# Will this change to a Trainium2 kernel pass its check?

The kernel runs 3 model parts in a row (fnetl, yuan, dsdec) on the 8 cores of one Trainium2 chip. It is written with Tile and Bass and kept as a source tree under src/, which a build step joins into one file. The check builds it, runs it in the instruction-level simulator with the race detector on, and compares the outputs with a reference. The source before the change passes.

## The change

~~~diff
--- a/src/common/arena.py
+++ b/src/common/arena.py
@@ -1,3 +1,4 @@
+import math
 from dataclasses import dataclass
 from concourse import mybir
 SBUF_BYTES = 212_800
@@ -18,9 +19,9 @@
         for d in self.shape[1:]:
             n *= d
         return -(-n // ALIGN) * ALIGN
-def place(bufs):
+def fit(bufs):
     placed = []
-    for b in sorted((b for b in bufs if not b.on), key=lambda b: (b.born, -(b.dies - b.born), -b.bytes)):
+    for b in bufs:
         rivals = sorted((o for o in placed if o.born <= b.dies and b.born <= o.dies), key=lambda o: o.offset)
         at = 0
         for o in rivals:
@@ -28,9 +29,22 @@
                 break
             at = max(at, o.offset + o.bytes)
         b.offset = at
-        assert at + b.bytes <= SBUF_BYTES, f"{b.name}: {b.bytes} bytes do not fit at step {b.born} (at {at})"
         placed.append(b)
-    return {b.name: b for b in bufs}
+    return max(b.offset + b.bytes for b in placed)
+def place(bufs):
+    own = [b for b in bufs if not b.on]
+    size = [math.sqrt(b.bytes) * (b.dies - b.born + 2) for b in own]
+    best, seed = SBUF_BYTES + 1, 1
+    for attempt in range(400):
+        keys = []
+        for s in size:
+            seed = seed * 1103515245 + 12345 & 0x7FFFFFFF
+            keys.append(s * (1 + attempt / 200 * (seed / 0x7FFFFFFF - 0.5)))
+        used = fit([b for _, b in sorted(zip(keys, own), key=lambda x: (-x[0], x[1].name))])
+        if used <= SBUF_BYTES:
+            return {b.name: b for b in bufs}
+        best = min(best, used)
+    raise AssertionError(f"the buffers do not fit: {best} bytes at best")
 class Arena:
     def __init__(self, pool, bufs):
         self.pool, self.plan, self.live = pool, place(bufs), {}
--- a/src/common/kit.py
+++ b/src/common/kit.py
@@ -8,6 +8,10 @@
         self.ex = None
         self.stream = Stream(self, loads)
         self.evacs = 0
+    def warm(self, us, bank=7):
+        ps = self.ps.take(bank)
+        for _ in range(int(us / 0.22)):
+            self.nc.tensor.matmul(ps[:, :], self.ident[:], self.sb["zeros"][:], start=True, stop=True)
     def evac(self, out, in_, scale=None):
         self.evacs += 1
         if self.evacs % 2:
--- a/src/common/setup.py
+++ b/src/common/setup.py
@@ -9,6 +9,7 @@
     return [
         Buf("ident", (P, P), BF16, 0, end),
         Buf("select", (P, len(TILES), HALF), BF16, 0, STEP["over"]),
+        Buf("zeros", (P, 512), BF16, 0, end),
         Buf("minus_half", (P, 1), F32, 0, end),
         Buf("ones", (P, P), F32, 0, end),
         *(Buf(f"land.{name}", (P, n), BF16, 0, end, landing=True) for name, n in LANDINGS.items()),
@@ -17,13 +18,13 @@
         Buf("mean_of", (CORES, P), F32, 0, end),
     ]
 def clear(k):
+    k.ident = k.sb["ident"]
+    consts.identity(k.nc, k.ident[:])
     for name in ("thin0", "thin1"):
-        k.nc.gpsimd.memset(k.sb["land." + name][:], 0.0)
+        k.nc.vector.memset(k.sb["land." + name][:], 0.0)
 def run(k):
     nc = k.nc
-    ident = k.sb["ident"]
-    consts.identity(nc, ident[:])
-    k.ident = ident
+    nc.gpsimd.memset(k.sb["zeros"][:], 0.0)
     nc.vector.memset(k.sb["minus_half"][:], -0.5)
     nc.vector.memset(k.sb["ones"][:], 1.0)
     nc.vector.memset(k.sb["one_bf"][:], 1.0)
--- a/src/common/stream.py
+++ b/src/common/stream.py
@@ -1,16 +1,29 @@
 from dataclasses import dataclass
+RING = 24
+DMA = 16
 @dataclass
 class Load:
     buf: str
-    dst: object
-    src: object
+    parts: object
     step: int
 class Stream:
     def __init__(self, kit, loads):
-        self.kit, self.loads = kit, list(loads)
+        self.kit, self.loads, self.turn = kit, list(loads), 0
+        self.ring = [kit.tc.alloc_semaphore(f"stream{i}") for i in range(RING)]
     def pump(self, step):
-        nc = self.kit.nc
+        kit, batch = self.kit, []
         while self.loads and self.loads[0].step <= step:
-            load = self.loads.pop(0)
-            nc.sync.dma_start(out=load.dst(self.kit.sb[load.buf]), in_=load.src(self.kit.ins))
+            batch.append(self.loads.pop(0))
+        while batch:
+            now, batch = batch[:RING], batch[RING:]
+            done = {}
+            with kit.tc.tile_critical(name=f"stream_{self.turn}", done=done):
+                for load in now:
+                    sem = self.ring[self.turn % RING]
+                    self.turn += 1
+                    tile = kit.sb[load.buf]
+                    parts = load.parts(tile, kit.ins)
+                    for dst, src in parts:
+                        kit.nc.sync.dma_start(out=dst, in_=src).then_inc(sem, DMA)
+                    done[(sem, DMA * len(parts))] = [tile]
 
--- a/src/common/vectors.py
+++ b/src/common/vectors.py
@@ -45,9 +45,9 @@
         nc.scalar.dma_start(out=vrow[r.row : r.row + r.rows, r.at : r.at + r.cols], in_=src)
 def load_own(k):
     name, n = OWN
-    pid = k.nc.sync.partition_id()
+    pid = k.nc.scalar.partition_id()
     src = k.ins[name][:].rearrange("(k p) -> k p", p=P)
-    k.nc.sync.dma_start(out=k.sb["vecs"][TOTAL - n : TOTAL, :], in_=src[k.bass.ds(pid * n, n), :])
+    k.nc.scalar.dma_start(out=k.sb["vecs"][TOTAL - n : TOTAL, :], in_=src[k.bass.ds(pid * n, n), :])
 def columns(k):
     nc, cols = k.nc, k.sb["cols"]
     ps = k.ps.flip((0, 1))
@@ -82,10 +82,10 @@
         cols = slice(512 * h, 512 * h + 512)
         for i, pick in enumerate((0, 3, 4)):
             spread(k, k.sb["f.bc"][:, i, cols], [(five, pick)], cols, 2 + (3 * h + i) % 4)
-        spread(k, k.sb["f.bias"][:, cols], [(five, 1), (five, 2)], cols, 6 + h)
+        spread(k, k.sb["f.bias"][:, cols], [(five, 1), (five, 2)], cols, 4 + h)
     spread(k, k.sb["y.gm"][:], [(slice(32, 36), 0)], slice(0, 512), 2)
     spread(k, k.sb["d.ga"][:], [(slice(64, 68), 0)], slice(0, 512), 3)
     spread(k, k.sb["d.gm"][:], [(slice(64, 68), 0)], slice(512, 1024), 4)
     spread(k, k.sb["d.gc"][:], [(slice(96, 97), 0)], slice(0, 512), 5)
-    spread(k, k.sb["d.cs"][:].rearrange("b i f -> b (i f)"), [(slice(96, 97), 0)], slice(512, 576), 6)
+    spread(k, k.sb["d.cs"][:].rearrange("b i f -> b (i f)"), [(slice(96, 97), 0)], slice(512, 576), 2)
 
--- a/src/dsdec/plan.py
+++ b/src/dsdec/plan.py
@@ -2,9 +2,9 @@
 from src.common.steps import STEP
 from src.common.stream import Load
 from src.common.types import BF16, CORES, F32, P
+from src.yuan.plan import down_parts, tiles
 from src.dsdec.config import CC, HALF, HEADS, KV, LAT, PAD, ROT, ROW, S, SEQS, SI
 BLOCKS = 3
-TAIL = HALF - 2 * P
 ROWS = SEQS * PAD
 def bufs():
     def b(name, shape, dtype, born, dies, landing=False, on=""):
@@ -68,36 +68,25 @@
     ]
 def loads():
     out = []
-    def load(buf, dst, src, step):
-        out.append(Load("d." + buf, dst, src, STEP[step]))
-    def tiles(name):
-        return lambda ins: ins["dsdec_" + name][:, :].rearrange("(k p) n -> p k n", p=P)
+    def load(buf, parts, step):
+        out.append(Load("d." + buf, parts, STEP[step]))
     def cache(b, step):
         for name in ("lat", "rot"):
-            load(
-                f"{name}{b}",
-                lambda t: t[:],
-                lambda ins, name=name: ins[f"dsdec_{name}_past"][b].rearrange("(p i) c -> p i c", p=P),
-                step,
-            )
-    load("uk", lambda t: t[:], lambda ins: ins["dsdec_w_uk"][:, :, :].rearrange("(k p) h e -> p k (h e)", p=P), "att")
-    load("wq", lambda t: t[:], tiles("w_q"), "att")
-    load("wkv", lambda t: t[:], tiles("w_kv"), "att")
+            past = f"dsdec_{name}_past"
+            load(f"{name}{b}", lambda t, ins, past=past: [(t[:], ins[past][b].rearrange("(p i) c -> p i c", p=P))], step)
+    def heads(name):
+        return lambda t, ins: [(t[:], ins["dsdec_" + name][:, :, :].rearrange("(k p) h e -> p k (h e)", p=P))]
+    def whole(name):
+        return lambda t, ins: [(t[:], tiles(ins["dsdec_" + name][:, :]))]
+    load("uk", heads("w_uk"), "att")
+    load("wq", whole("w_q"), "att")
+    load("wkv", whole("w_kv"), "att")
     cache(0, "o")
     cache(1, "o")
-    load("uv", lambda t: t[:], lambda ins: ins["dsdec_w_uv"][:, :, :].rearrange("(k p) h e -> p k (h e)", p=P), "o")
+    load("uv", heads("w_uv"), "o")
     cache(2, "query")
-    load("wo", lambda t: t[:], tiles("w_o"), "query")
-    for u in range(2):
-        at = u * HALF
-        load(
-            "wd",
-            lambda t, u=u: t[:, u, :2, :],
-            lambda ins, at=at: ins["dsdec_w_down"][at : at + 2 * P, :].rearrange("(b p) n -> p b n", p=P),
-            "gate",
-        )
-        load("wd", lambda t, u=u: t[:TAIL, u, 2, :], lambda ins, at=at: ins["dsdec_w_down"][at + 2 * P : at + HALF, :], "gate")
-    for i, name in enumerate(("w_gate", "w_up")):
-        load("wgu", lambda t, i=i: t[:, :, i, :], tiles(name), "last")
+    load("wo", whole("w_o"), "query")
+    load("wd", lambda t, ins: down_parts(t, ins["dsdec_w_down"], HALF), "gate")
+    load("wgu", lambda t, ins: [(t[:, :, i, :], tiles(ins["dsdec_" + n][:, :])) for i, n in enumerate(("w_gate", "w_up"))], "last")
     return out
 
--- a/src/fnetl/dft.py
+++ b/src/fnetl/dft.py
@@ -4,12 +4,12 @@
     k.nc.vector.memset(k.sb["f.rows"][32:64, :, :], 0.0)
     k.nc.vector.memset(k.sb["f.xres"][32:64, :], 0.0)
 def own_rows(k):
-    pid = k.nc.sync.partition_id()
+    pid = k.nc.scalar.partition_id()
     x = k.ins["fnetl_x"][:, :].rearrange("(r two) d -> two r d", two=2)
     xres = k.sb["f.xres"]
     from_row = k.bass.ds(pid * HALF, HALF)
-    k.nc.sync.dma_start(out=xres[0:HALF, :], in_=x[1, from_row, :])
-    k.nc.sync.dma_start(out=xres[64:ROWS, :], in_=x[0, from_row, :])
+    k.nc.scalar.dma_start(out=xres[0:HALF, :], in_=x[1, from_row, :])
+    k.nc.scalar.dma_start(out=xres[64:ROWS, :], in_=x[0, from_row, :])
 def tables(k):
     nc, rows, tT = k.nc, k.sb["f.rows"], k.sb["f.tT"]
     for i in range(2):
@@ -23,13 +23,13 @@
         else:
             nc.scalar.mul(out, view, -1.0)
 def positions(k):
-    nc, x, tT, aT = k.nc, k.sb["f.x"], k.sb["f.tT"], k.sb["f.aT"]
+    nc, tT, aT = k.nc, k.sb["f.tT"], k.sb["f.aT"]
     ps = [k.ps.take(b, cols=4 * P) for b in range(2, 6)]
     for t in range(TI):
         for d in range(DK):
             out = ps[d // 2][:, (d % 2) * 256 : (d % 2) * 256 + 2 * ROWS]
             first, last = t == 0 and d % 2 == 0, t == TI - 1 and d % 2 == 1
-            nc.tensor.matmul(out, x[:, t, d * P : (d + 1) * P], tT[:, t, :], start=first, stop=last)
+            nc.tensor.matmul(out, k.sb[f"f.x{t}"][:, d * P : (d + 1) * P], tT[:, t, :], start=first, stop=last)
     for h in range(4):
         view = ps[h][:].rearrange("p (d c) -> p d c", d=2)[:, :, : 2 * ROWS]
         k.evac(aT[:, 2 * h : 2 * h + 2, :], view)
@@ -37,12 +37,12 @@
     nc, aT = k.nc, k.sb["f.aT"]
     ps = [k.ps.take(b, rows=ROWS) for b in (6, 7)]
     for d in range(DK):
-        for i, table in enumerate((k.sb["f.cosd"], k.sb["f.sind"])):
+        for i, table in enumerate((k.sb[f"f.cosd{d // 2}"], k.sb[f"f.sind{d // 2}"])):
             for h in range(2):
                 nc.tensor.matmul(
                     ps[h][:, :],
                     aT[:, d, i * ROWS : (i + 1) * ROWS],
-                    table[:, d, h * 512 : (h + 1) * 512],
+                    table[:, d % 2, h * 512 : (h + 1) * 512],
                     start=d == 0 and i == 0,
                     stop=d == DK - 1 and i == 1,
                 )
--- a/src/fnetl/mlp.py
+++ b/src/fnetl/mlp.py
@@ -12,7 +12,7 @@
         ps = k.ps.next(banks)
         for d in range(DK):
             nc.tensor.matmul(ps[:, :TOKENS], w[:, d, m * P : (m + 1) * P], x1T[:, :, d, :], start=d == 0, stop=d == DK - 1)
-        bias = k.cols["fnetl_b_m0up"][:, m : m + 1]
+        bias = k.sb["f.bup"][:, m : m + 1]
         for out, in_ in zip(by_tile(hT[:, m, :]), by_core(ps[:, :TOKENS])):
             nc.scalar.activation(out, in_, ACT.Gelu_apprx_tanh, bias=bias)
         yield 1.1
--- a/src/fnetl/norm1.py
+++ b/src/fnetl/norm1.py
@@ -1,6 +1,6 @@
 from src.common import norms
-from src.common.types import ACT, ALU, P
-from src.fnetl.config import BASE, DK, EPS, HALF, ROWS
+from src.common.types import ALU, P
+from src.fnetl.config import BASE, DK, EPS, HALF, HK, ROWS
 def run(k, mixed):
     nc, v, xhat = k.nc, k.sb["f.v"], k.sb["f.xhat"]
     mean, rstd = norms.added_stats(k, v[:], [m[:, :] for m in mixed], k.sb["f.xres"], k.sb["f.small"][:ROWS, 0:16], EPS)
@@ -8,8 +8,10 @@
     for cols in (slice(0, half), slice(half, 2 * half)):
         nc.vector.tensor_scalar(xhat[:, cols], v[:, cols], mean, rstd, op0=ALU.subtract, op1=ALU.mult)
     ps = turned(k)
+    view = ps[:, : DK * ROWS].rearrange("p (d r) -> p d r", d=DK)
+    for copy, (i, base) in zip((nc.vector.tensor_copy, nc.scalar.copy), enumerate(BASE.values())):
+        copy(k.sb["f.src1"][:, i], view[:, :, base : base + HALF])
     for par in BASE:
-        gained(k, ps, par)
         send(k, par)
     residual(k, mean, rstd)
 def turned(k):
@@ -18,15 +20,21 @@
     for d in range(DK):
         k.nc.tensor.transpose(ps[:, d * ROWS : (d + 1) * ROWS], xhat[:, d * P : (d + 1) * P], k.ident[:ROWS, :ROWS])
     return ps
-def gained(k, ps, par):
-    nc, src = k.nc, k.sb["f.src1"][:, list(BASE).index(par)]
+def fold(k, bank):
+    nc, w, gain = k.nc, k.sb["f.wup"], k.cols["fnetl_g_a0"]
+    bias = k.sb["f.bup"]
+    shift = k.sb["f.shift"]
+    nc.vector.tensor_copy(shift[:], k.cols["fnetl_b_a0"])
+    ps = k.ps.take(bank, cols=HK)
+    for m in range(HK):
+        for d in range(DK):
+            nc.tensor.matmul(ps[:, m : m + 1], w[:, d, m * P : (m + 1) * P], shift[:, d : d + 1], start=d == 0, stop=d == DK - 1)
+    nc.vector.tensor_tensor(bias[:], ps[:, :], k.cols["fnetl_b_m0up"], op=ALU.add)
     for d in range(DK):
-        gain, bias = k.cols["fnetl_g_a0"][:, d : d + 1], k.cols["fnetl_b_a0"][:, d : d + 1]
-        own = ps[:, d * ROWS + BASE[par] : d * ROWS + BASE[par] + HALF]
         if d % 2:
-            nc.scalar.activation(src[:, d, :], own, ACT.Identity, bias=bias, scale=gain)
+            nc.scalar.mul(w[:, d, :], w[:, d, :], gain[:, d : d + 1])
         else:
-            nc.vector.tensor_scalar(src[:, d, :], own, gain, bias, op0=ALU.mult, op1=ALU.add)
+            nc.vector.tensor_scalar_mul(w[:, d, :], w[:, d, :], gain[:, d : d + 1])
 def send(k, par):
     k.ex.gather(k.sb["f.x1T." + par][:], k.sb["f.src1"][:, list(BASE).index(par)], "R p k t -> S p R k t")
 def residual(k, mean, rstd):
--- a/src/fnetl/norm2.py
+++ b/src/fnetl/norm2.py
@@ -21,10 +21,11 @@
 def landings(nc):
     return {par: nc.dram_tensor("f_out_" + par, [8, HALF, D], BF16) for par in BASE}
 def store(k, par):
-    y, landing = k.sb["f.y." + par], k.out_landings[par]
-    k.ex.gather(landing[:, :, :], y[own(par), :], "R q d -> S R q d")
+    k.ex.gather(k.out_landings[par][:, :, :], k.sb["f.y." + par][own(par), :], "R q d -> S R q d")
+def output(k):
     rows = k.outs[0][:, :].rearrange("(r q two) d -> two r q d", q=HALF, two=2)
-    k.nc.sync.dma_start(out=rows[1 if par == "odd" else 0], in_=landing[:, :, :])
+    for par in BASE:
+        k.nc.sync.dma_start(out=rows[1 if par == "odd" else 0], in_=k.out_landings[par][:, :, :])
 def even(k, banks):
     run(k, "even", sums(k, "even", banks))
     yield 1.4
--- a/src/fnetl/plan.py
+++ b/src/fnetl/plan.py
@@ -10,12 +10,11 @@
         return Buf("f." + name, shape, dtype, STEP[born], STEP[dies], on=on)
     out = [
         b("rows", (ROWS, 2, T), BF16, "start", "dft"),
-        b("x", (P, TI, 1024), BF16, "start", "dft"),
+        *(b(f"x{i}", (P, 1024), BF16, "start", "dft") for i in range(TI)),
         b("xres", (ROWS, 1024), BF16, "start", "norm1"),
         b("tT", (P, TI, 2 * ROWS), BF16, "start", "dft"),
         b("aT", (P, DK, 2 * ROWS), BF16, "dft", "dft"),
-        b("cosd", (P, DK, 1024), BF16, "start", "dft"),
-        b("sind", (P, DK, 1024), BF16, "start", "dft"),
+        *(b(f"{n}{i}", (P, 2, 1024), BF16, "start", "dft") for n in ("cosd", "sind") for i in range(DK // 2)),
         b("bc", (ROWS, 3, 1024), BF16, "start", "over"),
         b("bias", (ROWS, 1024), F32, "start", "norm1"),
         b("wup", (P, DK, 512), BF16, "start", "down"),
@@ -25,6 +24,8 @@
         b("res", (ROWS, 1024), F32, "norm1", "over"),
         b("src1", (P, 2, DK, HALF), BF16, "norm1", "down"),
         b("small", (P, 64), F32, "norm1", "over"),
+        b("bup", (P, HK), F32, "dft", "down"),
+        b("shift", (P, DK), BF16, "dft", "norm1"),
         b("over", (P, 200), F32, "norm2", "over"),
         b("diag", (HALF, HALF), F32, "norm2", "over"),
     ]
@@ -42,25 +43,24 @@
     return ap.rearrange("(r two) d -> two r d", two=2)[parity]
 def loads():
     out = []
-    def load(buf, dst, src, step="start"):
-        out.append(Load("f." + buf, dst, src, STEP[step]))
-    for i, table in enumerate(("fnetl_cos_t", "fnetl_sin_t")):
-        for par, base in BASE.items():
-            load(
-                "rows",
-                lambda t, base=base, i=i: t[base : base + HALF, i, :],
-                lambda ins, table=table, par=par: rows_of(ins[table][:, :], 1 if par == "odd" else 0),
-            )
+    def load(buf, parts):
+        out.append(Load("f." + buf, parts, STEP["start"]))
+    def own_tables(t, ins):
+        tables = enumerate((ins["fnetl_cos_t"], ins["fnetl_sin_t"]))
+        return [
+            (t[base : base + HALF, i, :], rows_of(table[:, :], 1 if par == "odd" else 0))
+            for i, table in tables
+            for par, base in BASE.items()
+        ]
+    load("rows", own_tables)
     for i in range(TI):
-        load("x", lambda t, i=i: t[:, i, :], lambda ins, i=i: ins["fnetl_x"][i * P : (i + 1) * P, :])
-    for k in range(0, DK, 2):
+        load(f"x{i}", lambda t, ins, i=i: [(t[:], ins["fnetl_x"][i * P : (i + 1) * P, :])])
+    for i in range(DK // 2):
         for buf, table in (("cosd", "fnetl_cos_d"), ("sind", "fnetl_sin_d")):
-            load(
-                buf,
-                lambda t, k=k: t[:, k : k + 2, :],
-                lambda ins, k=k, table=table: ins[table][k * P : (k + 2) * P, :].rearrange("(k p) e -> p k e", p=P),
-            )
-    load("wup", lambda t: t[:], lambda ins: ins["fnetl_w_m0up"][:, :].rearrange("(k p) n -> p k n", p=P))
-    load("wdn", lambda t: t[:], lambda ins: ins["fnetl_w_m0down"][:, :].rearrange("(k p) n -> p k n", p=P))
+            load(f"{buf}{i}", lambda t, ins, i=i, table=table: [(t[:], tiles(ins[table][2 * i * P : 2 * (i + 1) * P, :]))])
+    load("wup", lambda t, ins: [(t[:], tiles(ins["fnetl_w_m0up"][:, :]))])
+    load("wdn", lambda t, ins: [(t[:], tiles(ins["fnetl_w_m0down"][:, :]))])
     return out
+def tiles(ap):
+    return ap.rearrange("(k p) n -> p k n", p=P)
 
--- a/src/schedule.py
+++ b/src/schedule.py
@@ -18,6 +18,8 @@
         k.bass, k.filler = bass, order.Filler()
         k.out_landings = {**norm2.landings(k.nc), **bulk_mlp.landings(k.nc)}
         landings = k.sb.landings() + [t[:, :, :] for t in k.out_landings.values()]
+        dft.pads(k)
+        k.stream.pump(STEP["start"])
         setup.clear(k)
         with exchange.opened(tc, landings) as k.ex, tc.manual_schedule():
             begin(k)
@@ -25,8 +27,6 @@
             yuan(k)
             dsdec(k)
 def begin(k):
-    dft.pads(k)
-    k.stream.pump(STEP["start"])
     vectors.load(k)
     dft.own_rows(k)
     vectors.load_own(k)
@@ -34,40 +34,43 @@
     dft.tables(k)
     dft.positions(k)
     vectors.columns(k)
+def fnet(k):
+    mixed = dft.features(k)
     vectors.run(k)
-def fnet(k):
-    norm1.run(k, dft.features(k))
+    norm1.fold(k, 2)
+    norm1.run(k, mixed)
     k.stream.pump(STEP["norm1"])
     prepare.masks(k)
     prepare.swap(k)
     cache.pads(k)
     cache.rotation(k)
+    prepare.tables(k, 1)
+    prepare.fold(k)
     order.run(mlp.up(k, "odd", (0, 1, 2, 3)))
+    k.stream.pump(STEP["down"])
     order.run(mlp.down(k, "odd", (0, 1, 2, 3)))
     order.run(mlp.up(k, "even", FILL))
+    parts = norm2.sums(k, "odd", (0, 1))
+    norm2.run(k, "odd", parts)
     k.filler.add("down.even", mlp.down(k, "even", FILL))
-    parts = norm2.sums(k, "odd", (0, 1))
     k.filler.fill(3.5)
-    norm2.run(k, "odd", parts)
     handover.send(k, (2, 3))
     k.filler.finish("down.even")
-    prepare.tables(k, 0)
-    prepare.fold(k)
-    k.filler.add("norm2.even", norm2.even(k, (4, 5)))
-    k.filler.finish("norm2.even")
-    norm2.store(k, "odd")
+    k.warm(3)
 def yuan(k):
-    k.stream.pump(STEP["qkv"])
     qkv.run(k)
     k.stream.pump(STEP["att"])
     attend.last_scores(k, 0)
     scored = attend.bulk_scores(k, (4, 5))
+    k.filler.add("norm2.even", norm2.even(k, (6, 7)))
     attend.last_mix(k, (1, 2))
     thin_path.project(k, 3)
     attend.bulk_softmax(k, scored)
     k.stream.pump(STEP["o"])
     order.run(attend.bulk_mix(k, scored, (6, 7, 4, 5)))
     order.run(bulk_o.project(k, FILL))
+    k.filler.finish("norm2.even")
+    norm2.store(k, "odd")
     x2 = thin_path.attended(k, 0)
     thin_path.mlp(k, x2, (1, 2, 3))
     k.stream.pump(STEP["sum"])
@@ -79,15 +82,14 @@
     thin_path.finish(k, 0)
     query.run(k, (0, 1, 2, 3))
     k.stream.pump(STEP["query"])
-    thin_path.store(k)
     order.run(cache.turn_cache(k, 2, FILL))
     order.run(bulk_mlp.token_norms(k, (4, 5)))
     k.filler.add("gate_up", bulk_mlp.gate_up(k, FILL))
     newtoken.run(k, 3)
     dsdec_attend.queries(k, 0)
     scored = dsdec_attend.scores(k, 1)
+    total = dsdec_attend.soften(k, *scored)
     k.filler.fill(3)
-    total = dsdec_attend.soften(k, *scored)
     dsdec_attend.flip(k, (0, 3))
     dsdec_attend.mix(k, total, 1)
     k.filler.fill(3)
@@ -96,6 +98,8 @@
     k.filler.finish("gate_up")
     k.stream.pump(STEP["gate"])
     k.stream.pump(STEP["last"])
+    norm2.output(k)
+    thin_path.store(k)
     rstd = finish.attended(k, (0, 1, 2))
     k.filler.add("down", bulk_mlp.down(k, FILL))
     k.filler.finish("down")
--- a/src/yuan/plan.py
+++ b/src/yuan/plan.py
@@ -4,16 +4,15 @@
 from src.common.types import BF16, CORES, F32, P
 from src.yuan.config import BULK, DK, HALF, HEADS, SLOT, T, TILES
 BLOCKS = 3
-TAIL = HALF - 2 * P
 def bufs():
     def b(name, shape, dtype, born, dies, landing=False, on=""):
         return Buf("y." + name, shape, dtype, STEP[born], STEP[dies], landing, on)
     return [
         b("w3", (P, DK, 3, 256), BF16, "norm1", "qkv"),
-        b("whigh", (P, DK, 3, 256), BF16, "norm1", "over"),
-        b("tmp", (P, 2, 768), F32, "norm2", "over"),
-        b("cs", (P, 3, 2, P), BF16, "norm1", "over"),
-        b("csT", (P, 2, T), F32, "norm2", "qkv"),
+        b("whigh", (P, DK, 3, 256), BF16, "norm1", "norm1"),
+        b("tmp", (P, 2, 768), F32, "norm1", "norm1"),
+        b("cs", (P, 3, 2, P), BF16, "norm1", "norm1"),
+        b("csT", (P, 2, T), F32, "norm1", "qkv"),
         b("swap", (P, P), BF16, "norm1", "qkv"),
         b("rope", (P, 3, T), F32, "qkv", "o"),
         b("plain", (P, 2, T), BF16, "qkv", "qkv"),
@@ -31,7 +30,7 @@
         b("mixT", (P, HEADS, T), BF16, "att", "o"),
         b("wo", (P, HEADS, 2048), BF16, "norm1", "o"),
         b("wgu", (P, 2 * DK, 2, 2 * HALF), BF16, "norm1", "gate"),
-        b("wd", (P, 2, BLOCKS, 2048), BF16, "qkv", "last"),
+        b("wd", (P, 2, BLOCKS, 2048), BF16, "down", "last"),
         b("gm", (P, 512), BF16, "start", "mlp"),
         b("part1", (P, 512), BF16, "o", "o"),
         b("recv1", (P, CORES, 512), BF16, "start", "mlp", on="land.thin0"),
@@ -66,36 +65,28 @@
     ]
 def loads():
     out = []
-    def load(buf, dst, src, step="norm1"):
-        out.append(Load("y." + buf, dst, src, STEP[step]))
-    def tiles(name, rows=slice(None)):
-        return lambda ins: ins["yuan_" + name][rows, :].rearrange("(k p) n -> p k n", p=P)
-    for buf, half in (("w3", 0), ("whigh", 1)):
-        for i, name in enumerate(("w_q", "w_k", "w_v")):
-            load(buf, lambda t, i=i: t[:, :, i, :], tiles(name, slice(half * 1024, half * 1024 + 1024)))
-    for i, name in enumerate(("cos", "sin")):
-        load(
-            "cs",
-            lambda t, i=i: t[:, :2, i, :64],
-            lambda ins, name=name: ins["yuan_" + name][: 2 * P, :].rearrange("(t p) f -> p t f", p=P),
-        )
-        load("cs", lambda t, i=i: t[: T - 2 * P, 2, i, :64], lambda ins, name=name: ins["yuan_" + name][2 * P :, :])
-    load("wo", lambda t: t[:], tiles("w_o"))
-    for i, name in enumerate(("w_gate", "w_up")):
-        load("wgu", lambda t, i=i: t[:, :, i, :], tiles(name))
+    def load(buf, parts, step="norm1"):
+        out.append(Load("y." + buf, parts, STEP[step]))
+    def qkv(half):
+        rows = slice(half * DK * P, (half + 1) * DK * P)
+        return lambda t, ins: [(t[:, :, i, :], tiles(ins["yuan_" + n][rows, :])) for i, n in enumerate(("w_q", "w_k", "w_v"))]
+    def rotary(t, ins):
+        tables = [(i, ins["yuan_" + n]) for i, n in enumerate(("cos", "sin"))]
+        full = [(t[:, :2, i, :64], table[: 2 * P, :].rearrange("(t p) f -> p t f", p=P)) for i, table in tables]
+        return full + [(t[: T - 2 * P, 2, i, :64], table[2 * P :, :]) for i, table in tables]
+    load("w3", qkv(0))
+    load("whigh", qkv(1))
+    load("cs", rotary)
+    load("wo", lambda t, ins: [(t[:], tiles(ins["yuan_w_o"][:, :]))])
+    load("wgu", lambda t, ins: [(t[:, :, i, :], tiles(ins["yuan_" + n][:, :])) for i, n in enumerate(("w_gate", "w_up"))])
+    load("wd", lambda t, ins: down_parts(t, ins["yuan_w_down"], HALF), "down")
+    return out
+def tiles(ap):
+    return ap.rearrange("(k p) n -> p k n", p=P)
+def down_parts(t, w, half):
+    out = []
     for u in range(2):
-        at = u * HALF
-        load(
-            "wd",
-            lambda t, u=u: t[:, u, :2, :],
-            lambda ins, at=at: ins["yuan_w_down"][at : at + 2 * P, :].rearrange("(b p) n -> p b n", p=P),
-            "qkv",
-        )
-        load(
-            "wd",
-            lambda t, u=u: t[:TAIL, u, 2, :],
-            lambda ins, at=at: ins["yuan_w_down"][at + 2 * P : at + HALF, :],
-            "qkv",
-        )
+        full = w[u * half : u * half + 2 * P, :].rearrange("(b p) n -> p b n", p=P)
+        out += [(t[:, u, :2, :], full), (t[: half - 2 * P, u, 2, :], w[u * half + 2 * P : (u + 1) * half, :])]
     return out
 
~~~

## Review

The change moves the loads into tile_critical blocks with a ring of 24 semaphores, and reworks placement, stores and warm-up. Question: in which order does src/schedule.py run its stages, and where do the streams, the exchange and the manual schedule begin?

~~~text
$ cat -n src/schedule.py | sed -n '1,80p'
1	from concourse import bass
2	from src.common import exchange, order, setup, vectors
3	from src.common.kit import Kit
4	from src.common.steps import STEP
5	from src.dsdec import attend as dsdec_attend
6	from src.dsdec import cache, finish, newtoken, query
7	from src.dsdec import plan as dsdec_plan
8	from src.fnetl import dft, handover, mlp, norm1, norm2
9	from src.fnetl import plan as fnetl_plan
10	from src.yuan import attend, bulk_mlp, bulk_o, prepare, qkv, thin_path
11	from src.yuan import plan as yuan_plan
12	FILL = (4, 5, 6, 7)
13	def run(tc, ins, outs):
14	    bufs = setup.bufs() + vectors.bufs() + fnetl_plan.bufs() + yuan_plan.bufs() + dsdec_plan.bufs()
15	    loads = fnetl_plan.loads() + yuan_plan.loads() + dsdec_plan.loads()
16	    with tc.sbuf_pool(name="arena", bufs=1) as sbuf, tc.psum_pool(name="banks", bufs=1) as psum:
17	        k = Kit(tc, ins, outs, sbuf, psum, bufs, loads)
18	        k.bass, k.filler = bass, order.Filler()
19	        k.out_landings = {**norm2.landings(k.nc), **bulk_mlp.landings(k.nc)}
20	        landings = k.sb.landings() + [t[:, :, :] for t in k.out_landings.values()]
21	        setup.clear(k)
22	        with exchange.opened(tc, landings) as k.ex, tc.manual_schedule():
23	            begin(k)
24	            fnet(k)
25	            yuan(k)
26	            dsdec(k)
27	def begin(k):
28	    dft.pads(k)
29	    k.stream.pump(STEP["start"])
30	    vectors.load(k)
31	    dft.own_rows(k)
32	    vectors.load_own(k)
33	    setup.run(k)
34	    dft.tables(k)
35	    dft.positions(k)
36	    vectors.columns(k)
37	    vectors.run(k)
38	def fnet(k):
39	    norm1.run(k, dft.features(k))
40	    k.stream.pump(STEP["norm1"])
41	    prepare.masks(k)
42	    prepare.swap(k)
43	    cache.pads(k)
44	    cache.rotation(k)
45	    order.run(mlp.up(k, "odd", (0, 1, 2, 3)))
46	    order.run(mlp.down(k, "odd", (0, 1, 2, 3)))
47	    order.run(mlp.up(k, "even", FILL))
48	    k.filler.add("down.even", mlp.down(k, "even", FILL))
49	    parts = norm2.sums(k, "odd", (0, 1))
50	    k.filler.fill(3.5)
51	    norm2.run(k, "odd", parts)
52	    handover.send(k, (2, 3))
53	    k.filler.finish("down.even")
54	    prepare.tables(k, 0)
55	    prepare.fold(k)
56	    k.filler.add("norm2.even", norm2.even(k, (4, 5)))
57	    k.filler.finish("norm2.even")
58	    norm2.store(k, "odd")
59	def yuan(k):
60	    k.stream.pump(STEP["qkv"])
61	    qkv.run(k)
62	    k.stream.pump(STEP["att"])
63	    attend.last_scores(k, 0)
64	    scored = attend.bulk_scores(k, (4, 5))
65	    attend.last_mix(k, (1, 2))
66	    thin_path.project(k, 3)
67	    attend.bulk_softmax(k, scored)
68	    k.stream.pump(STEP["o"])
69	    order.run(attend.bulk_mix(k, scored, (6, 7, 4, 5)))
70	    order.run(bulk_o.project(k, FILL))
71	    x2 = thin_path.attended(k, 0)
72	    thin_path.mlp(k, x2, (1, 2, 3))
73	    k.stream.pump(STEP["sum"])
74	    order.run(bulk_o.attended(k, (4, 5, 6)))
75	    order.run(cache.turn_up_keys(k, FILL))
76	    order.run(cache.turn_cache(k, 0, FILL))
77	    order.run(cache.turn_cache(k, 1, FILL))
78	def dsdec(k):
79	    thin_path.finish(k, 0)
80	    query.run(k, (0, 1, 2, 3))
~~~

The done argument of tile_critical has likely a page in docs/. Question: which pages and lines of docs/ speak of tile_critical or of done?

~~~text
$ grep -rnE 'tile_critical|done=' docs
(library or docs, not printed)
~~~

The docs grep points to docs/trainium-docs/programming-models/02-tile.md lines 118 to 160. Question: which conditions does that section set for done, semaphore sharing and many DMAs on one semaphore?

~~~text
$ cat -n docs/trainium-docs/programming-models/02-tile.md | sed -n '114,172p'
(library or docs, not printed)
~~~

The change renames buffers, moves some birth steps and adds a pump call at down. Question: which step numbers does src/common/steps.py assign, and does a step called down exist before qkv?

~~~text
$ cat -n src/common/steps.py | sed -n '1,40p'
1	ORDER = "start dft norm1 up down norm2 over qkv att o mlp sum query attend mix gate last end".split()
2	STEP = {name: i for i, name in enumerate(ORDER)}
~~~

The change adds warm on bank 7 to src/common/kit.py, before evac. Question: on which engines does evac in src/common/kit.py write?

~~~text
$ cat -n src/common/kit.py | sed -n '1,60p'
1	from src.common.arena import Arena
2	from src.common.banks import Banks
3	from src.common.stream import Stream
4	class Kit:
5	    def __init__(self, tc, ins, outs, sbuf, psum, bufs, loads):
6	        self.tc, self.nc, self.ins, self.outs = tc, tc.nc, ins, outs
7	        self.sb, self.ps = Arena(sbuf, bufs), Banks(psum)
8	        self.ex = None
9	        self.stream = Stream(self, loads)
10	        self.evacs = 0
11	    def evac(self, out, in_, scale=None):
12	        self.evacs += 1
13	        if self.evacs % 2:
14	            self.nc.vector.tensor_copy(out, in_) if scale is None else self.nc.vector.tensor_scalar_mul(out, in_, scale)
15	        else:
16	            self.nc.scalar.copy(out, in_) if scale is None else self.nc.scalar.mul(out, in_, scale)
~~~

The change moves norm2.even from step over into yuan() as a filler, with banks 6 and 7. Question: which tiles and banks does norm2.py touch in sums, run, store and even?

~~~text
$ cat -n src/fnetl/norm2.py | sed -n '1,60p'
1	from src.common import norms
2	from src.common.types import BF16
3	from src.fnetl.config import BASE, D, EPS, HALF, TILES
4	def own(par):
5	    return slice(BASE[par], BASE[par] + HALF)
6	def sums(k, par, banks):
7	    recv, out = k.sb["f.recv." + par], []
8	    for h, bank in enumerate(banks):
9	        ps = k.ps.take(bank)
10	        for j, (_, n) in enumerate(TILES):
11	            rhs = recv[: 8 * n, j, h * 512 : (h + 1) * 512]
12	            k.nc.tensor.matmul(ps[own(par), :], k.select[: 8 * n, j, :], rhs, start=j == 0, stop=j == len(TILES) - 1)
13	        out.append(ps[own(par), :])
14	    return out
15	def run(k, par, parts):
16	    nc, rows = k.nc, own(par)
17	    v, y, res, small, bc = (k.sb["f." + n] for n in ("v2." + par, "y." + par, "res", "small", "bc"))
18	    mean, rstd = norms.added_stats(k, v[rows, :], parts, res[rows, :], small[rows, 16:32], EPS)
19	    norms.centered_gain(nc, v[rows, :], v[rows, :], mean, bc[rows, 1, :])
20	    norms.scaled_bias(nc, y[rows, :], v[rows, :], rstd, bc[rows, 2, :])
21	def landings(nc):
22	    return {par: nc.dram_tensor("f_out_" + par, [8, HALF, D], BF16) for par in BASE}
23	def store(k, par):
24	    y, landing = k.sb["f.y." + par], k.out_landings[par]
25	    k.ex.gather(landing[:, :, :], y[own(par), :], "R q d -> S R q d")
26	    rows = k.outs[0][:, :].rearrange("(r q two) d -> two r q d", q=HALF, two=2)
27	    k.nc.sync.dma_start(out=rows[1 if par == "odd" else 0], in_=landing[:, :, :])
28	def even(k, banks):
29	    run(k, "even", sums(k, "even", banks))
30	    yield 1.4
31	    store(k, "even")
32	    yield 0.1
~~~

The same diff shortens y.tmp, y.cs and y.whigh to norm1 and lengthens y.wd. Question: which tiles of src/yuan/plan.py are born at qkv, att or o, where they could be placed on bytes of tiles that die at over?

~~~text
$ cat -n src/yuan/plan.py | sed -n '1,68p'
1	from src.common.arena import Buf
2	from src.common.steps import STEP
3	from src.common.stream import Load
4	from src.common.types import BF16, CORES, F32, P
5	from src.yuan.config import BULK, DK, HALF, HEADS, SLOT, T, TILES
6	BLOCKS = 3
7	TAIL = HALF - 2 * P
8	def bufs():
9	    def b(name, shape, dtype, born, dies, landing=False, on=""):
10	        return Buf("y." + name, shape, dtype, STEP[born], STEP[dies], landing, on)
11	    return [
12	        b("w3", (P, DK, 3, 256), BF16, "norm1", "qkv"),
13	        b("whigh", (P, DK, 3, 256), BF16, "norm1", "over"),
14	        b("tmp", (P, 2, 768), F32, "norm2", "over"),
15	        b("cs", (P, 3, 2, P), BF16, "norm1", "over"),
16	        b("csT", (P, 2, T), F32, "norm2", "qkv"),
17	        b("swap", (P, P), BF16, "norm1", "qkv"),
18	        b("rope", (P, 3, T), F32, "qkv", "o"),
19	        b("plain", (P, 2, T), BF16, "qkv", "qkv"),
20	        b("turned", (P, 2, 2, T), F32, "qkv", "qkv"),
21	        b("in", (P, CORES, SLOT // 2), F32, "start", "mlp", True),
22	        b("vin", (P, DK, T), BF16, "qkv", "qkv"),
23	        b("qT", (P, HEADS, T), BF16, "qkv", "o"),
24	        b("kT", (P, HEADS, T), BF16, "qkv", "o"),
25	        b("v", (P, 3, HEADS * P), BF16, "qkv", "o"),
26	        b("mask", (P, P + 64), BF16, "norm1", "o"),
27	        b("p", (P, 2, T), F32, "att", "o"),
28	        b("pn", (P, 5, T), BF16, "att", "o"),
29	        b("pT", (P, 2, 4 * P), BF16, "att", "o"),
30	        b("stat", (P, 16), F32, "att", "o"),
31	        b("mixT", (P, HEADS, T), BF16, "att", "o"),
32	        b("wo", (P, HEADS, 2048), BF16, "norm1", "o"),
33	        b("wgu", (P, 2 * DK, 2, 2 * HALF), BF16, "norm1", "gate"),
34	        b("wd", (P, 2, BLOCKS, 2048), BF16, "qkv", "last"),
35	        b("gm", (P, 512), BF16, "start", "mlp"),
36	        b("part1", (P, 512), BF16, "o", "o"),
37	        b("recv1", (P, CORES, 512), BF16, "start", "mlp", on="land.thin0"),
38	        b("x2", (P, 512), F32, "mlp", "query"),
39	        b("xg", (P, 512), BF16, "mlp", "mlp"),
40	        b("xT", (P, 4, P), BF16, "mlp", "mlp"),
41	        b("junk", (P, 512), BF16, "mlp", "mlp"),
42	        b("small", (P, 8), F32, "mlp", "mlp"),
43	        b("s", (P, HALF), BF16, "mlp", "mlp"),
44	        b("hid", (P, HALF), BF16, "mlp", "mlp"),
45	        b("hidT", (P, BLOCKS, 64), BF16, "mlp", "mlp"),
46	        b("part2", (P, 512), BF16, "mlp", "sum"),
47	        b("recv2", (P, CORES, 512), BF16, "start", "query", on="land.thin1"),
48	        b("resT", (P, 2, T), BF16, "qkv", "sum"),
49	        b("partb", (P, 16, BULK), BF16, "o", "sum"),
50	        b("partd", (P, 16, BULK), BF16, "last", "end"),
51	        b("recvb", (P, CORES, 2, BULK), BF16, "start", "sum", on="land.bulk0"),
52	        b("x2T", (P, 2, BULK), F32, "sum", "end"),
53	        b("x2g", (P, 2, BULK), BF16, "sum", "query"),
54	        b("sq", (P, 2, BULK), BF16, "sum", "sum"),
55	        b("ssrow", (1, BULK), F32, "sum", "query"),
56	        b("ss", (CORES, BULK), F32, "start", "attend", True),
57	        b("xall", (P, CORES, 2, BULK), BF16, "start", "gate", on="land.bulk1"),
58	        b("tok", (P, 4), F32, "attend", "attend"),
59	        b("diag", (P, 3, P), F32, "attend", "attend"),
60	        b("r2", (P, BULK), F32, "attend", "gate"),
61	        b("gs", (P, 2, 2, BULK), BF16, "attend", "gate"),
62	        b("hb", (P, 2 * BLOCKS, BULK), BF16, "attend", "last"),
63	        b("recvd", (P, CORES, 2, BULK), BF16, "start", "end", on="land.bulk0"),
64	        b("y1T", (P, 2, BULK), BF16, "end", "end"),
65	        b("rows", (P, 3, 256), BF16, "end", "end"),
66	    ]
67	def loads():
68	    out = []
~~~

The diff shows that f.bc, f.res and f.small end at over, while the qkv, att and o tiles follow; norm2.even and norm2.store of odd now run after bulk_o.project. Question: which lines of docs/ say what happens when an offset= tile is opened on bytes of a tile that is used later?

~~~text
$ grep -rnE 'offset=|deadlock|overlap.*(tile|slot)|release_inst|released' docs/trainium-docs/programming-models/02-tile.md
(library or docs, not printed)
~~~

The deferred norm2.even is a filler generator. Question: when does order.Filler advance a generator, at add or at fill and finish?

~~~text
$ cat -n src/common/order.py | sed -n '1,50p'
1	from collections import deque
2	class Filler:
3	    def __init__(self):
4	        self.jobs, self.done = deque(), set()
5	    def add(self, name, job):
6	        self.jobs.append((name, job))
7	    def fill(self, us):
8	        while us > 0 and self.jobs:
9	            name, job = self.jobs[0]
10	            try:
11	                us -= next(job)
12	            except StopIteration:
13	                self.done.add(name)
14	                self.jobs.popleft()
15	    def finish(self, name):
16	        while name not in self.done:
17	            self.fill(0.01)
18	def run(job):
19	    for _ in job:
20	        pass
~~~

The grep pointed to lines 48 to 62 of 02-tile.md: overlapping offset tiles are allowed, and the first write of the later tile waits for the last use of the earlier ones. order.Filler advances a generator only in fill or finish. Question: what does that page say of a tile read after a later tile was written on its bytes?

~~~text
$ cat -n docs/trainium-docs/programming-models/02-tile.md | sed -n '48,68p'
(library or docs, not printed)
~~~

Line 48 makes the first write of a later tile wait for the last use of earlier ones. Placed largest key first, y.partb and f.res compete for the same bytes. Question: what stands in bulk_o.project, and does it write y.partb while norm2.even is still to come?

~~~text
$ cat -n src/yuan/bulk_o.py | sed -n '1,40p'
1	from src.common.types import ACT, CORES, P
2	from src.yuan.config import BULK, HEADS
3	def project(k, banks):
4	    nc, mixT, wo, part = k.nc, k.sb["y.mixT"], k.sb["y.wo"], k.sb["y.partb"]
5	    for m in range(16):
6	        ps = k.ps.next(banks, cols=BULK)
7	        for h in range(HEADS):
8	            nc.tensor.matmul(ps[:, :], wo[:, h, m * P : (m + 1) * P], mixT[:, h, :BULK], start=h == 0, stop=h == HEADS - 1)
9	        k.evac(part[:, m, :], ps[:, :])
10	        yield 0.3
11	    k.ex.scatter(k.sb["y.recvb"][:], part[:], "R p (S m) t -> S p R m t")
12	    yield 0
13	def own_sum(k, recv, m, bank, extra=None):
14	    ps = k.ps.take(bank, cols=BULK)
15	    for r in range(CORES):
16	        k.nc.tensor.matmul(ps[:, :], k.ident[:], recv[:, r, m, :], start=r == 0, stop=extra is None and r == CORES - 1)
17	    if extra is not None:
18	        k.nc.tensor.matmul(ps[:, :], k.ident[:], extra, start=False, stop=True)
19	    return ps
20	def attended(k, banks):
21	    nc, x2T, x2g, sq = k.nc, k.sb["y.x2T"], k.sb["y.x2g"], k.sb["y.sq"]
22	    for m in range(2):
23	        ps = own_sum(k, k.sb["y.recvb"], m, banks[m], k.sb["y.resT"][:, m, :BULK])
24	        gain = k.cols["yuan_g_m own"][:, m : m + 1]
25	        nc.vector.tensor_scalar_mul(x2g[:, m, :], ps[:, :], gain)
26	        nc.scalar.activation(sq[:, m, :], ps[:, :], ACT.Square)
27	        nc.vector.tensor_copy(x2T[:, m, :], ps[:, :])
28	        yield 1.2
29	    sums = k.ps.take(banks[2], cols=BULK, rows=1)
30	    for m in range(2):
31	        nc.tensor.matmul(sums[:, :], k.sb["one_bf"][:], sq[:, m, :], start=m == 0, stop=m == 1)
32	    nc.scalar.copy(k.sb["y.ssrow"][:], sums[:, :])
33	    yield 0.3
34	    k.ex.gather(k.sb["y.ss"][:], k.sb["y.ssrow"][:], "R p t -> S (R p) t")
35	    k.ex.gather(k.sb["y.xall"][:], x2g[:], "R p m t -> S p R m t")
36	    yield 0
~~~

norm2.run hands f.res to norms.added_stats and f.bc to two further helpers. Question: which engine reads f.res and f.bc in src/common/norms.py?

~~~text
$ cat -n src/common/norms.py | sed -n '1,50p'
1	from src.common.types import ACT, ALU
2	STATS = 6
3	CHUNK = 512
4	def rsqrt(k, out, mean_square, eps, factor=1.0):
5	    k.nc.vector.tensor_scalar(out, mean_square, factor, eps, op0=ALU.mult, op1=ALU.add)
6	    rows, cols = out.shape
7	    first = out.start_partition()
8	    half = k.sb["minus_half"][first : first + rows, 0:1].to_broadcast([rows, cols])
9	    k.nc.gpsimd.tensor_tensor(out, out, half, op=ALU.pow)
10	def added_stats(k, v, parts, extra, small, eps):
11	    nc = k.nc
12	    rows = v.shape[0]
13	    stats = small[:, 4:16].rearrange("p (c s) -> p c s", c=2)
14	    for c, part in enumerate(parts):
15	        cols = slice(c * CHUNK, (c + 1) * CHUNK)
16	        nc.vector.tensor_tensor(v[:, cols], part, extra[:, cols], op=ALU.add)
17	        nc.vector.bn_stats(stats[:, c, :], v[:, cols])
18	    moments, rstd = small[:rows, 0:2], small[:rows, 2:3]
19	    nc.vector.bn_aggr(moments, stats)
20	    rsqrt(k, rstd, moments[:, 1:2], eps)
21	    return moments[:, 0:1], rstd
22	def centered_gain(nc, out, v, mean, gain):
23	    nc.vector.scalar_tensor_tensor(out, v, mean, gain, op0=ALU.subtract, op1=ALU.mult)
24	def scaled_bias(nc, out, v, rstd, bias):
25	    nc.vector.scalar_tensor_tensor(out, v, rstd, bias, op0=ALU.mult, op1=ALU.add)
26	def mean_square(nc, junk, v, out, scale):
27	    nc.scalar.activation(junk, v, ACT.Square, scale=scale, accum_out=out)
~~~

The last reads showed y.partb written by k.evac on nc.vector or nc.scalar, and f.res and f.bc read by nc.vector in norms.py. Those lines show that norm2.even's operands are needed after the new occupants of their bytes. Question for the check: does the build order this, or find a cycle?

## Verdict

1. norm2.even and norm2.store of odd move behind bulk_o.project (step o, 9 of steps.py). Filler.add advances nothing, so finish runs norm2.even there, and the store of odd is called right after it. f.res, f.bc, f.small and select still die at over (6).
2. Before, both ran ahead of qkv, so later tiles could take those bytes.
3. The new fit lets lifetimes that do not intersect share bytes. Worked by hand for the first attempt, largest key first: y.partb (steps 9 to 11) lands at 164480, and f.res (4096 bytes, 2 to 6) also at 164480. y.resT likely lies on f.bc. That this attempt fits is likely, not computed to the end.
4. 02-tile.md line 48: a tile's first write waits for the last use of tiles written earlier on its bytes. bulk_o.py line 9 writes y.partb through k.evac, on nc.vector or nc.scalar, and must wait for norms.py line 16, where nc.vector reads f.res for norm2.even. Under manual_schedule that read stands later on nc.vector: a cycle. This weighs most.
5. The stream's done= lists each whole tile at 16 per part, and Tile counts shared semaphores from section entry (line 147), so the ring looks ordered.
6. Open: moved PSUM banks, prepare.tables bank 1, norm1.fold's scaling, zeros against warm, remote landings, output stores. They weigh less than the cycle.

Forecast: deadlock.

## The check

~~~text
tile_stack_fnetl_yuan_dsdec.py: 38 modules, 1600 lines
E   concourse.bass_interp.DeadlockException: Deadlock detected!
E   Tile y.resT_883 (needed by I-884, InstDMACopy from src/yuan/qkv.py:41) is waiting for a slot of tag 'y.resT' (without tag= or offset=, a tile's tag is its name) of pool 'arena' (bufs=1); live tiles on the bytes of that tag's free slots: f.bc_333.
E   Tile y.qT_786 (needed by I-844, InstTensorTensor from src/yuan/qkv.py:29) is waiting for a slot of tag 'y.qT' (without tag= or offset=, a tile's tag is its name) of pool 'arena' (bufs=1); live tiles on the bytes of that tag's free slots: f.y.odd_685.
E   Tile y.v_845 (needed by I-855, InstTensorCopy from src/yuan/qkv.py:36) is waiting for a slot of tag 'y.v' (without tag= or offset=, a tile's tag is its name) of pool 'arena' (bufs=1); live tiles on the bytes of that tag's free slots: f.bc_333.
E   Tile ps6_60_866 (needed by I-867, InstMatmult from src/yuan/qkv.py:35) is waiting for a slot of tag 'ps6_60' (without tag= or offset=, a tile's tag is its name) of pool 'banks' (bufs=1); live tiles on the bytes of that tag's free slots: ps6_58_846.
E   If tiles on the same bytes must be live at the same time, give one of them other bytes, for example with offset= or a larger ring window.
Core 0 deadlocked waiting for tile slot y.resT_883 (space=SB, bytes=163840, tag=Some("y.resT_arena_95")) in I-884
Core 0 deadlocked waiting for tile slot y.qT_786 (space=SB, bytes=163840, tag=Some("y.qT_arena_95")) in I-844
Core 0 deadlocked waiting for tile slot y.v_845 (space=SB, bytes=196608, tag=Some("y.v_arena_95")) in I-855
Core 0 deadlocked waiting for tile slot ps6_60_866 (space=PSUM, bytes=262144, tag=Some("ps6_60_banks_98")) in I-867
(cores stuck: [0]; every core's waits and its program are in check.log)
1 failed
~~~

## Finding the cause

The check named f.bc under y.resT and y.v, and f.y.odd under y.qT, and stopped in the build as a wait on tile slots. Question: which banks and tiles do last_mix, bulk_softmax and bulk_mix in src/yuan/attend.py use, so that norm2.even could finish ahead of step o?

~~~text
$ cat -n src/yuan/attend.py | sed -n '1,80p'
1	from src.common.types import ACT, ALU, AXIS_X, P
2	from src.yuan.config import HEADS, SCALE, T, TILES
3	def top(k, ps, stat):
4	    k.nc.vector.tensor_reduce(out=stat, in_=ps, axis=AXIS_X, op=ALU.max)
5	    k.nc.vector.tensor_scalar_mul(stat, stat, -SCALE)
6	def soften(k, ps, p, pn, neg_top, total):
7	    cols = p.shape[1]
8	    k.nc.scalar.activation(p, ps, ACT.Exp, bias=neg_top, scale=SCALE, accum_out=total)
9	    k.nc.vector.reciprocal(total, total)
10	    k.nc.vector.scalar_tensor_tensor(pn, p, total, k.sb["y.rope"][:, 2, :cols], op0=ALU.mult, op1=ALU.mult)
11	def mix(k, out, pT, blocks, h):
12	    v = k.sb["y.v"]
13	    for i, n in enumerate(blocks):
14	        k.nc.tensor.matmul(out, v[:n, i, h * P : (h + 1) * P], pT[i], start=i == 0, stop=i == len(blocks) - 1)
15	def last_scores(k, bank):
16	    nc, qT, kT = k.nc, k.sb["y.qT"], k.sb["y.kT"]
17	    at, n = TILES[2]
18	    ps = k.ps.take(bank, cols=T)
19	    for h in range(HEADS):
20	        nc.tensor.matmul(ps[h * n : (h + 1) * n, :], qT[:, h, at : at + n], kT[:, h, :], start=True, stop=False)
21	    nc.tensor.matmul(ps[:, at:], k.ident[:], k.sb["y.mask"][:, P:], start=False, stop=True)
22	    stat = k.sb["y.stat"]
23	    top(k, ps[:, :], stat[:, 0:1])
24	    soften(k, ps[:, :], k.sb["y.p"][:, 0, :], k.sb["y.pn"][:, 0, :], stat[:, 0:1], stat[:, 1:2])
25	def last_mix(k, banks):
26	    pn, pT = k.sb["y.pn"][:, 0, :], k.sb["y.pT"][:, 0, :]
27	    at, n = TILES[2]
28	    ps = k.ps.flip(banks[:1], cols=3 * P)
29	    blocks = [P, P, n]
30	    for i, b in enumerate(blocks):
31	        k.nc.tensor.transpose(ps[:b, i * P : (i + 1) * P], pn[:, i * P : i * P + b], k.ident[:])
32	    k.nc.vector.tensor_copy(pT[:, : 2 * P], ps[:, : 2 * P])
33	    k.nc.scalar.copy(pT[:n, 2 * P : 3 * P], ps[:n, 2 * P :])
34	    out = k.ps.take(banks[1], cols=P)
35	    for h in range(HEADS):
36	        parts = [pT[:b, i * P + h * n : i * P + (h + 1) * n] for i, b in enumerate(blocks)]
37	        mix(k, out[:, h * n : (h + 1) * n], parts, blocks, h)
38	    k.nc.vector.tensor_copy(k.sb["y.mixT"][:, :, at : at + n], out[:, :].rearrange("p (h t) -> p h t", h=HEADS))
39	def bulk_scores(k, banks):
40	    nc, qT, kT, mask = k.nc, k.sb["y.qT"], k.sb["y.kT"], k.sb["y.mask"]
41	    out = []
42	    for tile, bank in zip((1, 0), banks):
43	        at, _ = TILES[tile]
44	        cols = at + P
45	        ps = k.ps.take(bank, cols=HEADS * cols)
46	        for h in range(HEADS):
47	            nc.tensor.matmul(ps[:, h * cols : (h + 1) * cols], qT[:, h, at : at + P], kT[:, h, :cols], start=True, stop=False)
48	            nc.tensor.matmul(ps[:, h * cols + at : (h + 1) * cols], k.ident[:], mask[:, :P], start=False, stop=True)
49	        out.append((tile, cols, ps))
50	    return out
51	def bulk_softmax(k, scored):
52	    for tile, cols, ps in scored:
53	        stat = k.sb["y.stat"][:, 2 + 4 * tile : 6 + 4 * tile]
54	        view = ps[:, :].rearrange("p (h c) -> p h c", h=HEADS)
55	        top(k, view, stat[:, :2])
56	        for h in range(HEADS):
57	            p, pn = k.sb["y.p"][:, h, :cols], k.sb["y.pn"][:, 1 + 2 * tile + h, :cols]
58	            soften(k, view[:, h, :], p, pn, stat[:, h : h + 1], stat[:, 2 + h : 3 + h])
59	def bulk_mix(k, scored, banks):
60	    for (tile, cols, _), flip_bank, mix_bank in zip(scored, banks[::2], banks[1::2]):
61	        at, pT = cols - P, k.sb["y.pT"][:, 1, :]
62	        n = cols // P
63	        ps = k.ps.flip((flip_bank,), cols=HEADS * cols)
64	        for h in range(HEADS):
65	            for i in range(n):
66	                col = (h * n + i) * P
67	                k.nc.tensor.transpose(ps[:, col : col + P], k.sb["y.pn"][:, 1 + 2 * tile + h, i * P : (i + 1) * P], k.ident[:])
68	        k.evac(pT[:, : HEADS * cols], ps[:, :])
69	        yield 0.3
70	        out = k.ps.take(mix_bank, cols=HEADS * P)
71	        for h in range(HEADS):
72	            parts = [pT[:, (h * n + i) * P : (h * n + i + 1) * P] for i in range(n)]
73	            mix(k, out[:, h * P : (h + 1) * P], parts, [P] * n, h)
74	        k.evac(k.sb["y.mixT"][:, :, at : at + P], out[:, :].rearrange("p (h t) -> p h t", h=HEADS))
75	        yield 0.3
~~~

attend.py is one half of the step between scores and o. Question: which tile does thin_path.project open, and is it born at o?

~~~text
$ cat -n src/yuan/thin_path.py | sed -n '1,40p'
1	from src.common import thin, thin_mlp
2	from src.common.types import ALU, GROUPS, P
3	from src.yuan.config import EPS, HALF, HEADS, THIN0, THIN_ROW
4	from src.yuan.qkv import words
5	def project(k, bank):
6	    mixT, wo = k.sb["y.mixT"], k.sb["y.wo"]
7	    ps = k.ps.take(bank)
8	    for h in range(HEADS):
9	        for g in range(GROUPS):
10	            w = wo[:, h, g * 512 : (g + 1) * 512]
11	            k.nc.tensor.matmul(thin.group(ps, g)[:, :], mixT[:, h, THIN_ROW:], w, start=h == 0, stop=h == HEADS - 1)
12	    thin.spread(k, ps, k.sb["y.part1"], k.sb["y.recv1"])
13	def attended(k, bank):
14	    ps = k.ps.take(bank)
15	    thin.total(k, ps, k.sb["y.recv1"], last=False)
16	    source = words(k)
17	    for j in range(GROUPS):
18	        for b in range(thin.BLOCKS):
19	            d = (j % 2) * 4 + b
20	            tokens = source[:, 7, d * 40 + 8 : (d + 1) * 40]
21	            k.nc.tensor.matmul(thin.group(ps, j)[:, b * P : (b + 1) * P], tokens, k.ident[:], start=False, stop=b == thin.BLOCKS - 1)
22	    return ps
23	def mlp(k, x2, banks):
24	    sb, nc = k.sb, k.nc
25	    thin.square_sum(k, x2[:, :], sb["y.junk"][:], sb["y.small"])
26	    nc.vector.tensor_tensor(sb["y.xg"][:], x2[:, :], sb["y.gm"][:], op=ALU.mult)
27	    thin.turn(k, sb["y.xg"], sb["y.xT"], banks[0])
28	    rstd = thin.rms(k, sb["y.small"], banks[1], EPS)
29	    nc.vector.tensor_copy(sb["y.x2"][:], x2[:, :])
30	    ps = thin_mlp.gate_up(k, sb["y.xT"], sb["y.wgu"], HALF, banks[2])
31	    thin_mlp.hidden(k, ps, HALF, rstd, sb["y.s"], sb["y.hid"])
32	    thin_mlp.turn_hidden(k, sb["y.hid"], sb["y.hidT"], HALF, banks[0])
33	    ps = thin_mlp.down(k, sb["y.hidT"], sb["y.wd"], HALF, banks[1])
34	    thin.spread(k, ps, sb["y.part2"], sb["y.recv2"])
35	def finish(k, bank):
36	    ps = k.ps.take(bank)
37	    thin.total(k, ps, k.sb["y.recv2"])
38	    k.nc.vector.tensor_tensor(k.sb["d.x"][:], ps[:, :], k.sb["y.x2"][:], op=ALU.add)
39	def store(k):
40	    for g in range(GROUPS):
~~~

f.bc, f.y.odd and the matrix k.select are all declared to die at over. Question: which lines in src/ name select or over as a lifetime end?

~~~text
$ grep -rnE 'select|"over"' src
src/common/setup.py:11:        Buf("select", (P, len(TILES), HALF), BF16, 0, STEP["over"]),
src/common/setup.py:32:    vectors.selectors(k)
src/common/setup.py:34:    selections(k)
src/common/setup.py:45:def selections(k):
src/common/setup.py:46:    nc, select = k.nc, k.sb["select"]
src/common/setup.py:47:    nc.vector.memset(select[:], 0.0)
src/common/setup.py:49:        consts.modulo(nc, select[: 8 * n, j, first : first + n], k.ident[: 8 * n, :], n)
src/common/setup.py:50:    k.select = select
src/common/consts.py:4:    nc.gpsimd.affine_select(
src/common/vectors.py:64:def selectors(k):
src/fnetl/norm2.py:12:            k.nc.tensor.matmul(ps[own(par), :], k.select[: 8 * n, j, :], rhs, start=j == 0, stop=j == len(TILES) - 1)
src/fnetl/plan.py:18:        b("bc", (ROWS, 3, 1024), BF16, "start", "over"),
src/fnetl/plan.py:24:        b("res", (ROWS, 1024), F32, "norm1", "over"),
src/fnetl/plan.py:26:        b("small", (P, 64), F32, "norm1", "over"),
src/fnetl/plan.py:29:        b("over", (P, 200), F32, "norm2", "over"),
src/fnetl/plan.py:30:        b("diag", (HALF, HALF), F32, "norm2", "over"),
src/fnetl/plan.py:36:            b("part." + par, (P, len(TILES), 1024), BF16, "down", "over"),
src/fnetl/plan.py:37:            b("recv." + par, (P, len(TILES), 1024), BF16, "start", "over", on=X2[par]),
src/fnetl/plan.py:38:            b("v2." + par, (ROWS, 1024), F32, "norm2", "over"),
src/fnetl/plan.py:39:            b("y." + par, (ROWS, 1024), BF16, "norm2", "over"),
src/yuan/prepare.py:26:        nc.gpsimd.affine_select(
~~~

The lifetimes are set in plan.py files and, for select, in src/common/setup.py. Question: what do lines 36 to 84 of the changed schedule.py hold?

~~~text
$ cat -n src/schedule.py | sed -n '36,84p'
36	    vectors.columns(k)
37	def fnet(k):
38	    mixed = dft.features(k)
39	    vectors.run(k)
40	    norm1.fold(k, 2)
41	    norm1.run(k, mixed)
42	    k.stream.pump(STEP["norm1"])
43	    prepare.masks(k)
44	    prepare.swap(k)
45	    cache.pads(k)
46	    cache.rotation(k)
47	    prepare.tables(k, 1)
48	    prepare.fold(k)
49	    order.run(mlp.up(k, "odd", (0, 1, 2, 3)))
50	    k.stream.pump(STEP["down"])
51	    order.run(mlp.down(k, "odd", (0, 1, 2, 3)))
52	    order.run(mlp.up(k, "even", FILL))
53	    parts = norm2.sums(k, "odd", (0, 1))
54	    norm2.run(k, "odd", parts)
55	    k.filler.add("down.even", mlp.down(k, "even", FILL))
56	    k.filler.fill(3.5)
57	    handover.send(k, (2, 3))
58	    k.filler.finish("down.even")
59	    k.warm(3)
60	def yuan(k):
61	    qkv.run(k)
62	    k.stream.pump(STEP["att"])
63	    attend.last_scores(k, 0)
64	    scored = attend.bulk_scores(k, (4, 5))
65	    k.filler.add("norm2.even", norm2.even(k, (6, 7)))
66	    attend.last_mix(k, (1, 2))
67	    thin_path.project(k, 3)
68	    attend.bulk_softmax(k, scored)
69	    k.stream.pump(STEP["o"])
70	    order.run(attend.bulk_mix(k, scored, (6, 7, 4, 5)))
71	    order.run(bulk_o.project(k, FILL))
72	    k.filler.finish("norm2.even")
73	    norm2.store(k, "odd")
74	    x2 = thin_path.attended(k, 0)
75	    thin_path.mlp(k, x2, (1, 2, 3))
76	    k.stream.pump(STEP["sum"])
77	    order.run(bulk_o.attended(k, (4, 5, 6)))
78	    order.run(cache.turn_up_keys(k, FILL))
79	    order.run(cache.turn_cache(k, 0, FILL))
80	    order.run(cache.turn_cache(k, 1, FILL))
81	def dsdec(k):
82	    thin_path.finish(k, 0)
83	    query.run(k, (0, 1, 2, 3))
84	    k.stream.pump(STEP["query"])
~~~

The lines showed that y.part1, born at o, is taken by thin_path.project, and that bulk_softmax uses tiles of att and banks 4 and 5, while norm2.even takes banks 6 and 7. The operands of norm2.even can live to att if it finishes before the pump of o. Question: does the check pass with those lifetimes?

The message names y.resT and y.v waiting for bytes of f.bc, and y.qT waiting for those of f.y.odd. schedule.py lines 65, 72 and 73 run norm2.even and norm2.store of odd after bulk_o.project, at step o (9). The lifetimes were left at over (6): f.bc, f.res, f.small, f.v2 and f.y in src/fnetl/plan.py, select in src/common/setup.py. The arena therefore put tiles of qkv on bytes of f.bc and f.y.odd. The last reads of these two stand behind the scores, which need y.qT, and the mixes, which need y.v, and those tiles wait for the last reads. The set-off is the move of norm2.even and the store without longer lifetimes. The try ends these lifetimes at att and runs the pair ahead of the pump of o.

~~~diff
--- a/src/common/setup.py
+++ b/src/common/setup.py
@@ -8,7 +8,7 @@
     end = STEP["end"]
     return [
         Buf("ident", (P, P), BF16, 0, end),
-        Buf("select", (P, len(TILES), HALF), BF16, 0, STEP["over"]),
+        Buf("select", (P, len(TILES), HALF), BF16, 0, STEP["att"]),
         Buf("zeros", (P, 512), BF16, 0, end),
         Buf("minus_half", (P, 1), F32, 0, end),
         Buf("ones", (P, P), F32, 0, end),
--- a/src/fnetl/plan.py
+++ b/src/fnetl/plan.py
@@ -15,15 +15,15 @@
         b("tT", (P, TI, 2 * ROWS), BF16, "start", "dft"),
         b("aT", (P, DK, 2 * ROWS), BF16, "dft", "dft"),
         *(b(f"{n}{i}", (P, 2, 1024), BF16, "start", "dft") for n in ("cosd", "sind") for i in range(DK // 2)),
-        b("bc", (ROWS, 3, 1024), BF16, "start", "over"),
+        b("bc", (ROWS, 3, 1024), BF16, "start", "att"),
         b("bias", (ROWS, 1024), F32, "start", "norm1"),
         b("wup", (P, DK, 512), BF16, "start", "down"),
         b("wdn", (P, HK, 1024), BF16, "start", "norm2"),
         b("v", (ROWS, 1024), F32, "norm1", "norm1"),
         b("xhat", (ROWS, 1024), BF16, "norm1", "norm1"),
-        b("res", (ROWS, 1024), F32, "norm1", "over"),
+        b("res", (ROWS, 1024), F32, "norm1", "att"),
         b("src1", (P, 2, DK, HALF), BF16, "norm1", "down"),
-        b("small", (P, 64), F32, "norm1", "over"),
+        b("small", (P, 64), F32, "norm1", "att"),
         b("bup", (P, HK), F32, "dft", "down"),
         b("shift", (P, DK), BF16, "dft", "norm1"),
         b("over", (P, 200), F32, "norm2", "over"),
@@ -35,8 +35,8 @@
             b("hT." + par, (P, HK, TOKENS), BF16, "up", "norm2"),
             b("part." + par, (P, len(TILES), 1024), BF16, "down", "over"),
             b("recv." + par, (P, len(TILES), 1024), BF16, "start", "over", on=X2[par]),
-            b("v2." + par, (ROWS, 1024), F32, "norm2", "over"),
-            b("y." + par, (ROWS, 1024), BF16, "norm2", "over"),
+            b("v2." + par, (ROWS, 1024), F32, "norm2", "att"),
+            b("y." + par, (ROWS, 1024), BF16, "norm2", "att"),
         ]
     return out
 def rows_of(ap, parity):
--- a/src/schedule.py
+++ b/src/schedule.py
@@ -66,11 +66,11 @@
     attend.last_mix(k, (1, 2))
     thin_path.project(k, 3)
     attend.bulk_softmax(k, scored)
+    k.filler.finish("norm2.even")
+    norm2.store(k, "odd")
     k.stream.pump(STEP["o"])
     order.run(attend.bulk_mix(k, scored, (6, 7, 4, 5)))
     order.run(bulk_o.project(k, FILL))
-    k.filler.finish("norm2.even")
-    norm2.store(k, "odd")
     x2 = thin_path.attended(k, 0)
     thin_path.mlp(k, x2, (1, 2, 3))
     k.stream.pump(STEP["sum"])
--- a/src/yuan/plan.py
+++ b/src/yuan/plan.py
@@ -32,7 +32,7 @@
         b("wgu", (P, 2 * DK, 2, 2 * HALF), BF16, "norm1", "gate"),
         b("wd", (P, 2, BLOCKS, 2048), BF16, "down", "last"),
         b("gm", (P, 512), BF16, "start", "mlp"),
-        b("part1", (P, 512), BF16, "o", "o"),
+        b("part1", (P, 512), BF16, "att", "o"),
         b("recv1", (P, CORES, 512), BF16, "start", "mlp", on="land.thin0"),
         b("x2", (P, 512), F32, "mlp", "query"),
         b("xg", (P, 512), BF16, "mlp", "mlp"),
~~~

The build should find no cycle on y.resT, y.qT or y.v, since the tiles that norm2.even and the odd store use keep bytes of their own up to att. The placement likely fits, and the check likely passes; another hazard of the change, hidden so far by the failed build, could still appear.

~~~text
tile_stack_fnetl_yuan_dsdec.py: 38 modules, 1600 lines
E   concourse.bass_interp.WorkerRaceCondition: Worker process crashed during simulation: 1 (exit code 1), 2 (exit code 1), 3 (exit code 1), 6 (exit code 1), 7 (exit code 1), 8 (exit code 1)
E   Worker 1 raised bass_rust.RaceCondition: Multi-core race on land.thin1_101: prior op issued by core 0, current op issued by core 2 (detected on core 0)
E   WRITE(land.thin1_101) without proper synchronization with prior op READ(land.thin1_101) which is core 0 PE instruction #747, but this WRITE is only synchronized with core 0 PE instructions through #743.
E   Prior Instruction I-970 :  PE Matmult wait:S[DMAHOSTGEN3_88]>=32 out=[dt.float32@ps6_68_968_set+32768:[[512, 40], [1, 512]]] in=[dt.bfloat16@land.thin1_101_set+1024:[[4096, 128], [1, 512]], dt.bfloat16@select_224_set+40:[[120, 128], [1, 40]]] start_tensor_calc=False stop_tensor_calc=False tile_size=(128, 64) tile_position=(0, 64) ldweights=False  update:S[PE_88]++1 layer=timed_kernel
E   Current Instruction I-1243 :  PL RemoteDMABroadcastHostgenTriggerAnt wait:S[Activation_88]>=73 out=[dt.bfloat16@land.thin1_101_set+32768:[[4096, 24], [1, 4096]]] in=[dt.bfloat16@y.part2_1240_set+4096:[[512, 24], [1, 512]]] contiguous_bytes=1024 remote_sem=138 remote_sem_name=collective_13_88 local_sem_update=SyncUpdate(sync_type='semaphore', id=178, ant_name='DMAHOSTGEN1_88', update_mode='sem-add-imm', update_value=16, update_reg=None) src_stride_d=0 src_stride_i=262144 src_stride_j=0 dst_stride_s=1024 dst_stride_i=262144 dst_stride_j=0 dim_i=24 dim_j=1 dst_shared=False cce=0 cce_dtype=0 replica_group_size=8 port_peer_only=False  layer=timed_kernel
E   Prior READ AP: PhysicalAccessPattern(ap=[[4096, 128], [1, 512]], offset=1024, dtype=dt.bfloat16, dynamic_ap_info=None, memref='land.thin1_101', memsetref='land.thin1_101_set', shape_register=None, bass_ap=None)
E   Current WRITE AP: PhysicalAccessPattern(ap=[[4096, 24], [1, 512]], offset=33792, dtype=dt.bfloat16, dynamic_ap_info=None, memref='land.thin1_101', memsetref='land.thin1_101_set', shape_register=None, bass_ap=None)
E   Shadow view of prior READ:880
E   Shadow view of current WRITE:1264
E   Prior Instruction Traceback:
E     File "test_sim_stack_fnetl_yuan_dsdec.py", line 1161, in test_tile_stack_fnetl_yuan_dsdec
E       _rtest()
E     File "test_sim_stack_fnetl_yuan_dsdec.py", line 867, in test_tile_stack_fnetl_yuan_dsdec
E       _ret = tile_stack_fnetl_yuan_dsdec_kernel(tc, ins, outs)
E     File "src/main.py:8, in tile_stack_fnetl_yuan_dsdec_kernel
E       schedule__run(tc, ins, outs)
E     File "src/schedule.py:27, in schedule__run
E       schedule__yuan(k)
E     File "src/schedule.py:69, in schedule__yuan
E       k.filler.finish("norm2.even")
E     File "src/common/order.py:17, in finish
E       self.fill(0.01)
E     File "src/common/order.py:11, in fill
E       us -= next(job)
E     File "src/fnetl/norm2.py:30, in fnetl_norm2__even
E       fnetl_norm2__run(k, "even", fnetl_norm2__sums(k, "even", banks))
E     File "src/fnetl/norm2.py:12, in fnetl_norm2__sums
E       k.nc.tensor.matmul(ps[fnetl_norm2__own(par), :], k.select[: 8 * n, j, :], rhs, start=j == 0, stop=j == len(fnetl_config__TILES) - 1)
E   Current Instruction Traceback:
E     File "test_sim_stack_fnetl_yuan_dsdec.py", line 1161, in test_tile_stack_fnetl_yuan_dsdec
E       _rtest()
E     File "test_sim_stack_fnetl_yuan_dsdec.py", line 867, in test_tile_stack_fnetl_yuan_dsdec
E       _ret = tile_stack_fnetl_yuan_dsdec_kernel(tc, ins, outs)
E     File "src/main.py:8, in tile_stack_fnetl_yuan_dsdec_kernel
E       schedule__run(tc, ins, outs)
E     File "src/schedule.py:27, in schedule__run
E       schedule__yuan(k)
E     File "src/schedule.py:75, in schedule__yuan
E       yuan_thin_path__mlp(k, x2, (1, 2, 3))
E     File "src/yuan/thin_path.py:34, in yuan_thin_path__mlp
...
E       trigger = self.tc.nc.gpsimd.remote_dma_broadcast_einops(
E     File "concourse/bass.py", line 830, in remote_dma_broadcast_einops
E   (The other workers' errors are in this exception's `raised`, and on stderr.)
1 failed
~~~

The cycle is gone; the run reports that a write of y.part2 from core 2 into land.thin1 is not ordered behind the norm2.sums matmul 747 of core 0, only behind its PE work up to 743. Question: which pairs do the other workers' errors in check.log name?

~~~text
$ grep -rnE 'Multi-core race on|is only synchronized|SemaphoreRace|potentially conflicting' check.log
31:bass_rust.RaceCondition: Multi-core race on land.thin1_101: prior op issued by core 0, current op issued by core 2 (detected on core 0)
105:bass_rust.RaceCondition: Multi-core race on land.thin1_101: prior op issued by core 2, current op issued by core 0 (detected on core 2)
179:bass_rust.RaceCondition: Multi-core race on land.thin1_101: prior op issued by core 1, current op issued by core 0 (detected on core 1)
253:bass_rust.RaceCondition: Multi-core race on land.thin1_101: prior op issued by core 6, current op issued by core 1 (detected on core 6)
327:bass_rust.RaceCondition: Multi-core race on land.thin1_101: prior op issued by core 5, current op issued by core 1 (detected on core 5)
401:bass_rust.RaceCondition: Multi-core race on land.thin1_101: prior op issued by core 7, current op issued by core 1 (detected on core 7)
474:E   Worker 1 raised bass_rust.RaceCondition: Multi-core race on land.thin1_101: prior op issued by core 0, current op issued by core 2 (detected on core 0)
475:E   WRITE(land.thin1_101) without proper synchronization with prior op READ(land.thin1_101) which is core 0 PE instruction #747, but this WRITE is only synchronized with core 0 PE instructions through #743.
~~~

The race message gives land.thin1 as the tile, and the send of y.part1 goes out through thin.spread. Question: does thin.spread send a copy of the projection's PE result, so that its arrival would prove the PE work before it?

~~~text
$ cat -n src/common/thin.py | sed -n '1,45p'
1	from src.common import norms
2	from src.common.types import ACT, CORES, GROUP, GROUPS, P
3	BLOCKS = 4
4	KT = GROUPS * BLOCKS
5	FIRST = 8
6	def group(ps, g):
7	    return ps[g * GROUP : (g + 1) * GROUP]
8	def turn(k, x, xT, bank):
9	    ps = k.ps.flip((bank,), cols=512)
10	    for b in range(BLOCKS):
11	        k.nc.tensor.transpose(ps[:, b * P : (b + 1) * P], x[:, b * P : (b + 1) * P], k.ident[:])
12	    halves(k, xT[:].rearrange("p b r -> p (b r)"), ps)
13	def halves(k, out, ps):
14	    half = out.shape[1] // 2
15	    k.nc.vector.tensor_copy(out[:, :half], ps[:, :half])
16	    k.nc.scalar.copy(out[:, half:], ps[:, half : out.shape[1]])
17	def lhs(xT, kt):
18	    j, b = divmod(kt, BLOCKS)
19	    return xT[:, b, j * GROUP : (j + 1) * GROUP]
20	def project(k, ps, xT, columns, kts=range(KT)):
21	    for kt in kts:
22	        for g, w in enumerate(columns(kt)):
23	            n = w.free_size()
24	            k.nc.tensor.matmul(group(ps, g)[:, :n], lhs(xT, kt), w, start=kt == kts[0], stop=kt == kts[-1])
25	def spread(k, ps, part, recv):
26	    halves(k, part, ps)
27	    rows = [slice(g * GROUP + FIRST, (g + 1) * GROUP) for g in range(GROUPS)]
28	    k.ex.send([(recv[r], part[r, :]) for r in rows], repeat="R p n -> S p R n")
29	def total(k, ps, recv, last=True):
30	    for r in range(CORES):
31	        k.nc.tensor.matmul(ps[:, :], k.ident[:], recv[:, r, :], start=r == 0, stop=last and r == CORES - 1)
32	def square_sum(k, x, junk, small):
33	    k.nc.scalar.activation(junk, x, ACT.Square, accum_out=small[:, 0:1])
34	def rms(k, small, bank, eps):
35	    ps = k.ps.take(bank, cols=2)
36	    k.nc.tensor.matmul(ps[:, 0:1], k.sb["same_token"][:], small[:, 0:1], start=True, stop=True)
37	    norms.rsqrt(k, small[:, 1:2], ps[:, 0:1], eps)
38	    return small[:, 1:2]
~~~

The log names land.thin1 on each of the six workers that raised; the write of y.part2 against the norm2.sums read, ordered through PE 743, is printed for worker 1. spread sends a copy of the projection's PE result, so its arrival proves the PE work in front of that projection. Question: does the check pass with norm2.even ahead of thin_path.project?

The message names a write into land.thin1 by core 2 (thin_path.py line 34, y.part2 to y.recv2) and the read of f.recv.even by norm2.py line 12 on core 0, PE instruction 747; core 2 knows core 0's PE only through 743. Before its y.part2 a core must have y.part1 from all cores, through thin.total, which sums recv1 of each. y.part1 is a copy of the PE result of thin_path.project. That projection is traced ahead of norm2.even in schedule.py, so its arrival proves nothing of the matmuls behind it. In the old source norm2.even stood in fnet, ahead of the projection. The change's move of norm2.even behind thin_path.project set it off; the earlier patch kept that order.

~~~diff
--- a/src/schedule.py
+++ b/src/schedule.py
@@ -64,10 +64,10 @@
     scored = attend.bulk_scores(k, (4, 5))
     k.filler.add("norm2.even", norm2.even(k, (6, 7)))
     attend.last_mix(k, (1, 2))
+    k.filler.finish("norm2.even")
+    norm2.store(k, "odd")
     thin_path.project(k, 3)
     attend.bulk_softmax(k, scored)
-    k.filler.finish("norm2.even")
-    norm2.store(k, "odd")
     k.stream.pump(STEP["o"])
     order.run(attend.bulk_mix(k, scored, (6, 7, 4, 5)))
     order.run(bulk_o.project(k, FILL))
~~~

The race on land.thin1 should go, since each core's y.part1 now follows its reads of f.recv.even on the PE, and norm2.even still runs behind the scores. The check likely passes; a further hazard that the first race cut off could still show.

~~~text
tile_stack_fnetl_yuan_dsdec.py: 38 modules, 1600 lines
Relative error of output 0 in the simulator: 2.918e-03
Relative error of output 1 in the simulator: 5.871e-03
Relative error of output 2 in the simulator: 6.569e-03
1 passed
~~~

The fix was run again with one part left out at a time (lines of the changed kernel):
- src/common/setup.py:11: not needed, the check passes without it.
- src/fnetl/plan.py:18: needed; without it: E   concourse.bass_interp.DeadlockException: Deadlock detected!
- src/fnetl/plan.py:24: not needed, the check passes without it.
- src/fnetl/plan.py:26: not needed, the check passes without it.
- src/fnetl/plan.py:38: needed; without it: E   concourse.bass_interp.DeadlockException: Deadlock detected!
- src/schedule.py:67: needed; without it: E   concourse.bass_interp.DeadlockException: Deadlock detected!
- src/schedule.py:72: needed; without it: E   concourse.bass_interp.WorkerRaceCondition: Worker process crashed during simulation: 3 (exit code 1), 4 (exit code 1), 5 (exit code 1), 6 (exit code 1), 7 (exit code 1), 8 (exit code 1)
- src/yuan/plan.py:35: not needed, the check passes without it.

What is left of the fix, which passes:

~~~diff
--- a/src/fnetl/plan.py
+++ b/src/fnetl/plan.py
@@ -15,7 +15,7 @@
         b("tT", (P, TI, 2 * ROWS), BF16, "start", "dft"),
         b("aT", (P, DK, 2 * ROWS), BF16, "dft", "dft"),
         *(b(f"{n}{i}", (P, 2, 1024), BF16, "start", "dft") for n in ("cosd", "sind") for i in range(DK // 2)),
-        b("bc", (ROWS, 3, 1024), BF16, "start", "over"),
+        b("bc", (ROWS, 3, 1024), BF16, "start", "att"),
         b("bias", (ROWS, 1024), F32, "start", "norm1"),
         b("wup", (P, DK, 512), BF16, "start", "down"),
         b("wdn", (P, HK, 1024), BF16, "start", "norm2"),
@@ -35,8 +35,8 @@
             b("hT." + par, (P, HK, TOKENS), BF16, "up", "norm2"),
             b("part." + par, (P, len(TILES), 1024), BF16, "down", "over"),
             b("recv." + par, (P, len(TILES), 1024), BF16, "start", "over", on=X2[par]),
-            b("v2." + par, (ROWS, 1024), F32, "norm2", "over"),
-            b("y." + par, (ROWS, 1024), BF16, "norm2", "over"),
+            b("v2." + par, (ROWS, 1024), F32, "norm2", "att"),
+            b("y." + par, (ROWS, 1024), BF16, "norm2", "att"),
         ]
     return out
 def rows_of(ap, parity):
--- a/src/schedule.py
+++ b/src/schedule.py
@@ -64,13 +64,13 @@
     scored = attend.bulk_scores(k, (4, 5))
     k.filler.add("norm2.even", norm2.even(k, (6, 7)))
     attend.last_mix(k, (1, 2))
+    k.filler.finish("norm2.even")
+    norm2.store(k, "odd")
     thin_path.project(k, 3)
     attend.bulk_softmax(k, scored)
     k.stream.pump(STEP["o"])
     order.run(attend.bulk_mix(k, scored, (6, 7, 4, 5)))
     order.run(bulk_o.project(k, FILL))
-    k.filler.finish("norm2.even")
-    norm2.store(k, "odd")
     x2 = thin_path.attended(k, 0)
     thin_path.mlp(k, x2, (1, 2, 3))
     k.stream.pump(STEP["sum"])
~~~

## Why

The change ran norm2.even and the odd store after bulk_o.project in src/schedule.py, while f.bc and f.y in src/fnetl/plan.py ended at over. The build deadlocked: y.resT and y.v waited for bytes of f.bc, y.qT for those of f.y.odd, whose last reads stood behind the scores and mixes that need y.qT and y.v. Leaving out the longer lifetimes at line 18 or 38 of src/fnetl/plan.py brought a deadlock back; the runs do not isolate f.v2 from f.y.

The first try slipped by leaving norm2.even behind thin_path.project: y.part1 did not cover its later reads of land.thin1, and the write of y.part2 raced with one.

In these runs norm2.even failed behind thin_path.project, and held ahead of it with f.bc and f.y used inside their declared lifetimes.

Read before the verdict: src/schedule.py:1-80, docs/trainium-docs/programming-models/02-tile.md:114-172, src/common/steps.py:1-40, src/common/kit.py:1-60, src/fnetl/norm2.py:1-60, src/yuan/plan.py:1-68, src/common/order.py:1-50, docs/trainium-docs/programming-models/02-tile.md:48-68, src/yuan/bulk_o.py:1-40, src/common/norms.py:1-50.
